# Will this change to a Trainium2 kernel pass its check?

The kernel runs 3 model parts in a row (ditl, santa, persimmon) on the 8 cores of one Trainium2 chip. It is written with Tile and Bass and kept as a source tree under src/, which a build step joins into one file. The check builds it, runs it in the instruction-level simulator with the race detector on, and compares the outputs with a reference. The source before the change passes.

## The change

~~~diff
--- a/src/ditl/layer.py
+++ b/src/ditl/layer.py
@@ -69,6 +69,9 @@
     load_next(env)
     ffn.up(env, m)
     weights.down(env, range(2, 8))
+    santa_weights.up(env, (0, 1))
+    santa_weights.out(env)
+    santa_weights.up(env, (2,))
     ffn.down(env, m)
 def finish(env, cc, slot):
     m = env.ditl
--- a/src/persimmon/keys.py
+++ b/src/persimmon/keys.py
@@ -1,24 +1,19 @@
 from src.common.groups import Groups
-from src.common.section import section
 from src.common.types import BF16
-def unit(env, s, groups, n):
+def units(env, s, ns, banks):
     nc, c = env.nc, env.consts
-    pair = env.stream.get(f"c_k{n // 4}")[:, 2 * (n % 4) : 2 * (n % 4) + 2, :]
-    def matmuls(bank):
-        for i in range(8):
-            last = nc.tensor.transpose(bank.bitcast(BF16)[:, i * 128 : (i + 1) * 128], pair[:, i // 4, (i % 4) * 128 : (i % 4 + 1) * 128], c.ident[:])
-        return last
-    eng, up, copy = ((nc.vector, s.dve, nc.vector.tensor_copy), (nc.scalar, s.act, nc.scalar.copy))[n % 2 and n < 11]
-    groups.run(matmuls, (eng, up, lambda bank: [copy(pair.rearrange("p g f -> p (g f)"), bank.bitcast(BF16))]))
-def free(env, s, ns, banks):
-    kr = [env.stream.get(f"c_k{n // 4}") for n in ns]
-    s.free(s.pe, env.consts.ident, *kr)
-    for up in (s.dve, s.act):
-        s.free(up, *kr, *env.arena.banks(*banks))
-def turn(env, m, ns, which, banks):
-    with section(env, "c_keys", which) as s:
-        groups = Groups(env, s, banks)
-        for n in ns:
-            unit(env, s, groups, n)
-        free(env, s, ns[::4], banks)
+    groups = Groups(env, s, banks)
+    for n in ns:
+        kr = env.stream.get(f"c_k{n // 4}")
+        pair = kr[:, 2 * (n % 4) : 2 * (n % 4) + 2, :]
+        def matmuls(bank):
+            for i in range(8):
+                last = nc.tensor.transpose(bank.bitcast(BF16)[:, i * 128 : (i + 1) * 128], pair[:, i // 4, (i % 4) * 128 : (i % 4 + 1) * 128], c.ident[:])
+            return last
+        eng, up, copy = ((nc.vector, s.dve, nc.vector.tensor_copy), (nc.scalar, s.act, nc.scalar.copy))[n % 2 and n < 11]
+        bank = env.arena.psum[groups.banks[groups.at % len(banks)]]
+        groups.run(matmuls, (eng, up, lambda bank: [copy(pair.rearrange("p g f -> p (g f)"), bank.bitcast(BF16))]))
+        s.free(up, kr, bank)
+        s.free(s.pe, kr)
+    s.free(s.pe, c.ident)
 
--- a/src/persimmon/layer.py
+++ b/src/persimmon/layer.py
@@ -1,5 +1,4 @@
 from src.common import consts, exchange
-from src.common.groups import Groups
 from src.persimmon import keys, ln, out, plan, prepare, proj, scores, softmax, values, weights
 from src.persimmon import rotate as turns
 def load(env):
@@ -8,16 +7,9 @@
 def coefficients(env):
     prepare.coefficients(env, env.persimmon)
     consts.ready_pool(env)
-def turn_keys(env, ns, which, banks=(6, 7, 4, 5)):
-    keys.turn(env, env.persimmon, ns, which, banks)
-def turn_first_keys(env):
-    groups = []
-    def step(s, n):
-        groups or groups.append(Groups(env, s, (4, 5)))
-        keys.unit(env, s, groups[0], n)
-        if n == 3:
-            keys.free(env, s, [n], (4, 5))
-    return step
+def turn_keys(env):
+    units = iter(range(12))
+    return lambda s, n, banks: keys.units(env, s, [next(units) for _ in range(n)], banks)
 def load_projection(env, i):
     weights.projection(env, i)
 def load_values(env, js):
--- a/src/persimmon/weights.py
+++ b/src/persimmon/weights.py
@@ -1,14 +1,14 @@
 def keys(env, js):
     w = env.ins["persimmon_k_past"].rearrange("b h s d -> (b h s d)").rearrange("(g p f) -> p g f", p=128, f=512)
     for j in js:
-        env.stream.load(f"c_k{j}", [128, 8, 512], lambda t, j=j: [(t[:], w[:, 8 * j : 8 * j + 8, :])], slot=12 + j)
+        env.stream.load(f"c_k{j}", [128, 8, 512], lambda t, j=j: [(t[:], w[:, 8 * j : 8 * j + 8, :])], slot=(6, 12, 7)[j])
 def values(env, js):
     w = env.ins["persimmon_v_past"].rearrange("b h s d -> (b h s d)").rearrange("(g p f) -> p g f", p=128, f=512)
     for j in js:
-        env.stream.load(f"c_v{j}", [128, 8, 512], lambda t, j=j: [(t[:], w[:, 8 * j : 8 * j + 8, :])], slot=(8, 0, 1)[j])
+        env.stream.load(f"c_v{j}", [128, 8, 512], lambda t, j=j: [(t[:], w[:, 8 * j : 8 * j + 8, :])], slot=(8, 4, 5)[j])
 def projection(env, i):
     n = "qkv"[i]
     env.stream.load(f"c_w{n}", [128, 16, 256], lambda t: [(t[:], env.ins[f"persimmon_w_{n}"].rearrange("(p k) c -> p k c", k=16))], slot=9 + i)
 def out(env):
-    env.stream.load("c_o", [128, 16, 256], lambda t: [(t[:], env.ins["persimmon_w_o"].rearrange("(k p) c -> p k c", p=128))], slot=10)
+    env.stream.load("c_o", [128, 16, 256], lambda t: [(t[:], env.ins["persimmon_w_o"].rearrange("(k p) c -> p k c", p=128))], slot=13)
 
--- a/src/santa/layer.py
+++ b/src/santa/layer.py
@@ -13,8 +13,6 @@
     nc, m = env.nc, env.santa
     env.pack_b.turn(nc, env.arena.bank(3), env.consts.ident)
     fold.bias(env, m)
-    weights.out(env)
-    persimmon_weights.keys(env, (1, 2))
 def give(cc, slot, m, g, t):
     exchange.scatter(cc, slot, getattr(m, f"zo{g}{t}")[:], getattr(m, f"po{g}{t}")[:], "R (S i) f -> S (R i) f", i=16)
 def attention_half(env):
@@ -34,14 +32,15 @@
         out.load(env, m)
         persimmon.load(env)
         env.stream.behind(m.xt1)
-        weights.up(env, range(4))
-        persimmon.turn_keys(env, range(4, 12), 0)
+        weights.up(env, (3,))
+        warm.up(env, 20, 3)
         qkv.first(env, m)
         products = out.Products(env, m)
         attention.early(env, m, products)
         for t in range(3):
             give(cc, 3 + t, m, 0, t)
         qkv.later(env, m)
+        warm.up(env, 6, 3, 2)
         sums(env, 0, 0, (6, 7))
         attention.late(env, m, products, second(env, 0))
         share(env, cc, 9, 0)
@@ -79,25 +78,24 @@
         share(env, cc, 0, 1)
         stream.sent(m.h21a, m.h21b)
         persimmon.coefficients(env)
-        persimmon_weights.keys(env, (0,))
+        persimmon_weights.keys(env, range(3))
+        for i in range(3):
+            persimmon.load_projection(env, i)
         ffn.up(env, m, 0, 3, b_up)
         stream.pause()
+        persimmon.load_values(env, (0,))
         ditl.finish(env, cc, 2)
+        keys = persimmon.turn_keys(env)
         for part in range(4):
-            ffn.up(env, m, 1, part, b_up)
+            ffn.up(env, m, 1, part, b_up, (lambda s: keys(s, 2, (6, 7))) if part else None)
             stream.pause()
-            if part < 3:
-                persimmon.load_projection(env, part)
-            else:
-                persimmon.load_values(env, (0,))
-            if part in (1, 2):
-                out.add_bias(env, m, part - 1, 6, 2)
-        down(env, cc, 3, 1, 2, 0, persimmon.turn_first_keys(env))
+            (lambda: persimmon.load_values(env, (1,)), lambda: persimmon.load_values(env, (2,)), lambda: persimmon.load_output(env), lambda: None)[part]()
+            if part in (0, 1):
+                out.add_bias(env, m, part, 2, 2)
+        down(env, cc, 3, 1, 2, 0, lambda s, n: keys(s, 1, (4, 5)))
         ditl.store(env, 0, 1)
-        persimmon.load_values(env, (1,))
-        down(env, cc, 4, 1, 0, 1, lambda s, n: ffn.add_up(env, m, s, 1, 2, 4, per.work) if n == 2 else None)
+        down(env, cc, 4, 1, 0, 1, lambda s, n: (lambda: keys(s, 1, (2, 3)), lambda: keys(s, 1, (2, 3)), lambda: ffn.add_up(env, m, s, 1, 2, 4, per.work), lambda: None)[n]())
         ditl.store(env, 2, 3)
-        persimmon.load_values(env, (2,))
         down(env, cc, 5, 1, 1, 0, persimmon.norm(env), [lambda: persimmon.share(env, cc, 6)])
         ditl.store(env, 4, 5, 6, 7)
         ffn.sums(env, m, 1, 0, 2, 4)
@@ -127,7 +125,6 @@
         persimmon.rotate(env)
         exchange.switch(env, persimmon.share_rows(env, cc, 0), *(to_core_0(env, cc, 1 + t, 1, t) for t in (2, 0, 1)))
         store(env, 5, 3, 4)
-        persimmon.load_output(env)
         down(env, cc, 5, 0, 1, 0, persimmon.score(env))
         persimmon.base(env)
         persimmon.maxima(env)
--- a/src/santa/plan.py
+++ b/src/santa/plan.py
@@ -1,7 +1,7 @@
 from src.common.types import BF16, F32, KB
 A = 4 * KB
 T = A + 196 * KB
-SLOTS = [A + (100 + 8 * i) * KB for i in range(12)]
+SLOTS = [A + (100 + 8 * i if i < 12 else 8 * i - 20) * KB for i in range(15)]
 ROWS = lambda at: ([128, 2048], BF16, at)
 TABLE = {
     "wf": ([128, 8, 512], BF16, A + 44 * KB),
@@ -33,7 +33,7 @@
     "mix1": ([128, 2, 384], BF16, A + 2 * KB),
     "pairs32": ([128, 128], F32, A + 27 * KB),
     "pairs16": ([128, 128], BF16, A + 27 * KB + 512),
-    "po00": ROWS(SLOTS[5]), "po01": ROWS(SLOTS[5] + 4 * KB), "po02": ROWS(SLOTS[6]),
+    "po00": ROWS(SLOTS[12]), "po01": ROWS(SLOTS[12] + 4 * KB), "po02": ROWS(SLOTS[6]),
     "po10": ROWS(SLOTS[6] + 4 * KB), "po11": ROWS(SLOTS[9]), "po12": ROWS(SLOTS[9] + 4 * KB),
     "zo00": ROWS(SLOTS[10]), "zo01": ROWS(SLOTS[10] + 4 * KB), "zo02": ROWS(SLOTS[11]),
     "zo10": ROWS(SLOTS[11] + 4 * KB), "zo11": ROWS(SLOTS[8]), "zo12": ROWS(SLOTS[8] + 4 * KB),
@@ -52,6 +52,6 @@
     **{f"part0{t}": ROWS(A + (52 + 4 * t) * KB) for t in range(3)},
     **{f"z{t}": ROWS(A + (64 + 4 * t) * KB) for t in range(3)},
     **{f"y1{t}": ([128, 1024], BF16, A + (10, 24, 0)[t] * KB) for t in range(3)},
-    **{f"y0{t}": ([128, 1024], BF16, SLOTS[3] + 2 * t * KB) for t in range(3)},
+    **{f"y0{t}": ([128, 1024], BF16, SLOTS[14] + 2 * t * KB) for t in range(3)},
 }
 
--- a/src/santa/weights.py
+++ b/src/santa/weights.py
@@ -7,8 +7,8 @@
     env.stream.load("b_o", [128, 2, 2048], lambda t: [(t[:], tiled(env.ins["santa_w_o"], 0, 2))], slot=7)
 def up(env, js):
     for j in js:
-        env.stream.load(f"b_up{j}", [128, 16, 256], lambda t, j=j: [(t[:], tiled(env.ins["santa_w_up"], 0, 16, (256 * j, 256 * j + 256)))], slot=j)
+        env.stream.load(f"b_up{j}", [128, 16, 256], lambda t, j=j: [(t[:], tiled(env.ins["santa_w_up"], 0, 16, (256 * j, 256 * j + 256)))], slot=(4, 5, 13, 14)[j])
 def down(env, js):
     for j in js:
-        env.stream.load(f"b_down{j}", [128, 2, 2048], lambda t, j=j: [(t[:], tiled(env.ins["santa_w_down"], 2 * j, 2))], slot=4 + j)
+        env.stream.load(f"b_down{j}", [128, 2, 2048], lambda t, j=j: [(t[:], tiled(env.ins["santa_w_down"], 2 * j, 2))], slot=j)
 
~~~

## Review

Nothing has been printed yet beyond the change itself. The change moves weight slots in src/santa/weights.py and src/persimmon/weights.py, extends SLOTS in src/santa/plan.py and restructures the key turning in src/persimmon/keys.py. Old code already loaded keys into slots 12 to 14 with SLOTS of 12 entries. Where does the source set and use SLOTS, slot counts and stream?

~~~text
$ grep -rnE 'SLOTS|slots|Stream\(|stream\.(get|load|behind|pause|sent|[a-z_]+)\(' src
src/ditl/layer.py:47:        env.stream.behind(m.xt0, m.xt1)
src/ditl/layer.py:65:    env.stream.behind(m.mix0, m.mix1)
src/ditl/mod.py:20:    nc, c, n, w = env.nc, env.consts, TILES[part], env.stream.get(f"a_mod{part}")
src/ditl/weights.py:4:    env.stream.load(f"a_mod{part}", [128, cols.stop - cols.start], lambda t: [(t[:], env.ins["ditl_w_mod"][:, cols])], slot=(0, 6)[part])
src/ditl/weights.py:5:def rows(env, name, slots, js=None):
src/ditl/weights.py:6:    for j in js if js is not None else range(len(slots)):
src/ditl/weights.py:7:        env.stream.load(f"a_{name}{j}", [128, 4, 1024], lambda t, j=j: [(t[:], tiled(env.ins[f"ditl_w_{name}"], 4 * j, 4))], slot=slots[j])
src/ditl/weights.py:9:    env.stream.load("a_qkv", [128, 3, 8, 128], lambda t: [(t[:, i], env.ins[f"ditl_w_{n}"].rearrange("(p k) c -> p k c", k=8)) for i, n in enumerate("qkv")], slot=2)
src/ditl/weights.py:15:        env.stream.load(f"a_up{j}", [128, 8, 512], lambda t, part=part: [(t[:], tiled(env.ins["ditl_w_up"], 0, 8, part))], slot=(10, 11, 0, 1, 2, 3, 4, 5)[j])
src/ditl/ffn.py:13:            ps, w, hid = a.bank(4 + j % 4), env.stream.get(f"a_up{j}"), hidden(m)[j // 2]
src/ditl/ffn.py:37:            w = env.stream.get(f"a_down{k // 4}")
src/ditl/ffn.py:46:                s.free(s.pe, env.stream.get(f"a_down{k // 4}"))
src/ditl/ffn.py:53:        s.free(s.pe, *hidden(m), m.brow, c.ones, *(env.stream.get(f"a_down{j}") for j in (6, 7)))
src/ditl/qkv.py:15:    nc, a, c, w = env.nc, env.arena, env.consts, env.stream.get("a_qkv")
src/ditl/out.py:16:    ws = [env.stream.get(f"a_o{j}") for j in range(2)]
src/main.py:23:        env.stream = Stream(env)
src/common/stream.py:3:SLOTS = 12
src/common/stream.py:9:        self.sems = [env.tc.alloc_semaphore(f"slot{i}") for i in range(SLOTS + 3)]
src/common/stream.py:30:        at = RING + slot * SLOT if slot < SLOTS else CACHE + (slot - SLOTS) * SLOT
src/santa/layer.py:36:        env.stream.behind(m.xt1)
src/santa/layer.py:50:        env.stream.sent(m.po10, m.po11, m.po12)
src/santa/layer.py:80:        stream.sent(m.h21a, m.h21b)
src/santa/layer.py:84:        stream.pause()
src/santa/layer.py:88:            stream.pause()
src/santa/layer.py:111:    env.stream.sent(part)
src/santa/layer.py:144:        stream.pause()
src/santa/layer.py:146:        stream.close()
src/santa/plan.py:4:SLOTS = [A + (100 + 8 * i) * KB for i in range(12)]
src/santa/plan.py:36:    "po00": ROWS(SLOTS[5]), "po01": ROWS(SLOTS[5] + 4 * KB), "po02": ROWS(SLOTS[6]),
src/santa/plan.py:37:    "po10": ROWS(SLOTS[6] + 4 * KB), "po11": ROWS(SLOTS[9]), "po12": ROWS(SLOTS[9] + 4 * KB),
src/santa/plan.py:38:    "zo00": ROWS(SLOTS[10]), "zo01": ROWS(SLOTS[10] + 4 * KB), "zo02": ROWS(SLOTS[11]),
src/santa/plan.py:39:    "zo10": ROWS(SLOTS[11] + 4 * KB), "zo11": ROWS(SLOTS[8]), "zo12": ROWS(SLOTS[8] + 4 * KB),
src/santa/plan.py:55:    **{f"y0{t}": ([128, 1024], BF16, SLOTS[3] + 2 * t * KB) for t in range(3)},
src/santa/fold.py:14:    nc, wkv, wq = env.nc, env.stream.get("b_kv"), env.stream.get("b_q")
src/santa/fold.py:28:    nc, wkv, wq, ps = env.nc, env.stream.get("b_kv"), env.stream.get("b_q"), env.arena.bank(6)
src/santa/weights.py:7:    env.stream.load("b_o", [128, 2, 2048], lambda t: [(t[:], tiled(env.ins["santa_w_o"], 0, 2))], slot=7)
src/santa/weights.py:10:        env.stream.load(f"b_up{j}", [128, 16, 256], lambda t, j=j: [(t[:], tiled(env.ins["santa_w_up"], 0, 16, (256 * j, 256 * j + 256)))], slot=j)
src/santa/weights.py:13:        env.stream.load(f"b_down{j}", [128, 2, 2048], lambda t, j=j: [(t[:], tiled(env.ins["santa_w_down"], 2 * j, 2))], slot=4 + j)
src/santa/ffn.py:12:    return env.stream.get(f"b_up{n // 2}")[:, k, n % 2 * 128 : n % 2 * 128 + 128]
src/santa/ffn.py:26:        env.stream.go(nc.tensor)
(59 lines in all)
~~~

Line 9 of src/common/stream.py allocates one semaphore per slot for SLOTS + 3 slots, and line 30 puts slots 12 and up at CACHE. How does the stream order a load behind the previous holder of its slot?

~~~text
$ cat -n src/common/stream.py | sed -n '1,80p'
1	from src.common.types import BF16, KB
2	SLOT = 8 * KB
3	SLOTS = 12
4	RING = 104 * KB
5	CACHE = 80 * KB
6	class Stream:
7	    def __init__(self, env):
8	        self.env, self.loads = env, {}
9	        self.sems = [env.tc.alloc_semaphore(f"slot{i}") for i in range(SLOTS + 3)]
10	        self.gate, self.held = env.tc.alloc_semaphore("gate"), 0
11	        self.paused = env.tc.alloc_semaphore("paused")
12	    def behind(self, *sources):
13	        sp = self.env.nc.sync
14	        with self.env.tc.tile_critical(name="behind", done={(self.paused, 1): [t[:] for t in sources]}):
15	            sp.clobber_nop([sp.lower_ap(t[:]) for t in sources])
16	            sp.nop().then_inc(self.paused, 1)
17	    def sent(self, *sources):
18	        self.held += 1
19	        self.behind(*sources)
20	    def pause(self):
21	        self.held += 1
22	        with self.env.tc.tile_critical(name="pause", done={(self.paused, 1): []}):
23	            self.env.nc.sync.wait_ge(self.gate, self.held)
24	            self.env.nc.sync.nop().then_inc(self.paused, 1)
25	    def close(self):
26	        self.behind(*{t.name: t for t in self.loads.values()}.values())
27	    def go(self, engine):
28	        engine.nop().then_inc(self.gate, 1)
29	    def load(self, name, shape, srcs, slot):
30	        at = RING + slot * SLOT if slot < SLOTS else CACHE + (slot - SLOTS) * SLOT
31	        t = self.env.arena.place(f"w_{name}", shape, BF16, at)
32	        parts, done, sem = srcs(t), {}, self.sems[slot]
33	        with self.env.tc.tile_critical(name=f"load_{name}", done=done):
34	            for view, src in parts:
35	                self.env.nc.sync.dma_start(out=view, in_=src).then_inc(sem, 16)
36	            done[(sem, 16 * len(parts))] = [t[:]]
37	        self.loads[name] = t
38	        return t
39	    def get(self, name):
40	        return self.loads[name]
~~~

The stream places each load at a fixed address through arena.place (line 31), then issues its DMAs on nc.sync in a critical section whose done entry counts the semaphore of the slot. The new key turning is passed as a callback to ffn.up and down; the values loads stand outside those calls. Does ffn.up accept a sixth argument called once per section, and where do go, free and PSUM banks stand?

~~~text
$ cat -n src/santa/ffn.py | sed -n '1,80p'
1	from src.common.groups import Groups
2	from src.common.section import section
3	from src.common.types import ACT, ADD
4	from src.santa import config as cfg
5	FIRST, SECOND = [*range(0, 5), *range(8, 13)], [*range(5, 8), *range(13, 16)]
6	def moving(m, g, k):
7	    a, b = tokens(m, g)
8	    return a[:, :, FIRST.index(k), :] if k in FIRST else b[:, :, SECOND.index(k), :]
9	def tokens(m, g):
10	    return ((m.h2s0a, m.h2s0b), (m.h2s1a, m.h2s1b))[g]
11	def weights(env, n, k):
12	    return env.stream.get(f"b_up{n // 2}")[:, k, n % 2 * 128 : n % 2 * 128 + 128]
13	def up_first(env, m, bias):
14	    nc, a = env.nc, env.arena
15	    with section(env, "b_up0", 0) as s:
16	        for ks in (FIRST, SECOND):
17	            for n in range(4):
18	                for k in ks:
19	                    last = nc.tensor.matmul(a.bank(4 + n)[:, 0:384], weights(env, n, k), moving(m, 0, k), start=k == FIRST[0], stop=k == SECOND[-1])
20	                if ks is SECOND:
21	                    nc.scalar.wait_ge(s.pe.sem, s.pe.up(last))
22	                    s.act.up(gelu(env, m, s, 0, n, a.bank(4 + n), bias))
23	                    s.free(s.act, *a.banks(4 + n))
24	                    if n % 2:
25	                        s.free(s.act, getattr(m, f"hid0{n // 2}"))
26	        env.stream.go(nc.tensor)
27	        s.free(s.pe, *tokens(m, 0), *(env.stream.get(f"b_up{j}") for j in range(2)))
28	        s.free(s.act, m.cols)
29	def gelu(env, m, s, g, n, bank, bias):
30	    out = getattr(m, f"hid{g}{n // 2}")[:, n % 2, :].rearrange("p (t s i) -> p s t i", t=3, s=8)
31	    return env.nc.scalar.activation(out, bank[:, 0:384].rearrange("p (s t i) -> p s t i", s=8, t=3), ACT.Gelu_apprx_tanh, bias=m.cols[:, bias + n : bias + n + 1])
32	def up(env, m, g, part, bias, between=None):
33	    nc, a = env.nc, env.arena
34	    with section(env, f"b_up{g}{part}", part % 2) as s:
35	        groups = Groups(env, s, (4, 5))
36	        for n in (2 * part, 2 * part + 1):
37	            def matmuls(bank):
38	                for k in range(cfg.KT):
39	                    last = nc.tensor.matmul(bank[:, 0:384], weights(env, n, k), moving(m, g, k), start=k == 0, stop=k == cfg.KT - 1)
40	                return last
41	            groups.run(matmuls, (nc.scalar, s.act, lambda bank: [gelu(env, m, s, g, n, bank, bias)]))
42	            s.free(s.act, a.psum[4 + n % 2])
43	            if between and n % 2 == 0:
44	                between(s)
45	        if g == 0 and part == 3:
46	            nc.scalar.preload_act_table(ACT.Exp)
47	        env.stream.go(nc.tensor)
48	        s.free(s.pe, *tokens(m, g), env.stream.get(f"b_up{part}"))
49	        s.free(s.act, getattr(m, f"hid{g}{part}"), m.cols)
50	def down(env, m, g, t, which, between=None):
51	    nc, a, hids, part = env.nc, env.arena, [getattr(m, f"hid{g}{i}") for i in range(4)], getattr(m, f"part{g}{t}")
52	    ws = [env.stream.get(f"b_down{j}") for j in range(4)]
53	    with section(env, f"b_down{g}{t}", which) as s:
54	        groups = Groups(env, s, (6, 7))
55	        for nb in range(4):
56	            cols = slice(nb * 512, (nb + 1) * 512)
57	            def matmuls(bank):
58	                for k in range(cfg.HID):
59	                    last = nc.tensor.matmul(bank, hids[k // 2][:, k % 2, t * 128 : (t + 1) * 128], ws[k // 2][:, k % 2, cols], start=k == 0, stop=k == cfg.HID - 1)
60	                return last
61	            groups.run(matmuls, (nc.scalar, s.act, lambda bank: [nc.scalar.copy(part[:, cols], bank)]))
62	            s.free(s.act, a.psum[6 + nb % 2])
63	            out = s.act.n
64	            if between:
65	                between(s, nb)
66	        env.stream.go(nc.tensor)
67	        s.free(s.pe, *hids, *ws)
68	        s.free(s.act, part, at=out)
69	    return part
70	def add_up(env, m, s, g, t, b, stats=None, go=False):
71	    nc, a, z, y, x1 = env.nc, env.arena, getattr(m, f"z{t}"), getattr(m, f"y{g}{t}"), (m.x10, m.x11)[g]
72	    for pair in range(2):
73	        ps, cols = a.bank(b + pair), slice(512 * pair, 512 * pair + 512)
74	        for h in range(2):
75	            at = 512 * (pair + 2 * h)
76	            last = nc.tensor.matmul(ps[64 * h : 64 * h + 64], env.consts.fold[:, 48 * t : 48 * t + 64], z[:, at : at + 512], start=True, stop=True)
77	        if go and pair:
78	            env.stream.go(nc.tensor)
79	        nc.vector.wait_ge(s.pe.sem, s.pe.up(last))
80	        n = s.dve.up(nc.vector.tensor_tensor(out=y[:, cols], in0=ps, in1=x1[:, cols], op=ADD))
~~~

In src/santa/ffn.py, line 44 calls between(s) after the first product group of a part, so the sixth argument exists; lines 26, 47, 66 and 78 give the go counts on the tensor engine. How do Groups.run alternate banks and when does it wait for a bank to be drained?

~~~text
$ cat -n src/common/groups.py | sed -n '1,40p'
1	class Groups:
2	    def __init__(self, env, s, banks):
3	        self.env, self.s, self.banks, self.at = env, s, banks, 0
4	        self.freed = {b: None for b in banks}
5	    def run(self, matmuls, *outs):
6	        b = self.banks[self.at % len(self.banks)]
7	        self.at += 1
8	        for count, n in self.freed[b] or ():
9	            self.env.nc.tensor.wait_ge(count.sem, n)
10	        bank = self.env.arena.bank(b)
11	        n = self.s.pe.up(matmuls(bank))
12	        self.freed[b] = []
13	        for engine, count, f in outs:
14	            engine.wait_ge(self.s.pe.sem, n)
15	            for inst in f(bank):
16	                count.up(inst)
17	            self.freed[b].append((count, count.n))
18	        return bank
~~~

A fresh Groups starts with freed None for each bank, so in its first run on a bank PE waits for no earlier drain; the new keys.units builds one per call, hence two calls in one down section reuse bank 4 (or bank 2) with no wait seen so far. Further hazards: slots 4, 5 and 7 in ditl. What do the loads in src/ditl/layer.py import and follow?

~~~text
$ cat -n src/ditl/layer.py | sed -n '1,80p'
1	from src.common import bias, columns, consts, exchange, tokens, warm
2	from src.common.types import ACT, ALL
3	from src.ditl import attention, ffn, ln, mod, out, plan, qkv, weights
4	from src.santa import weights as santa_weights
5	def start(env):
6	    nc, m = env.nc, env.ditl
7	    nc.scalar.preload_act_table(ACT.Tanh)
8	    mod.load(env, m)
9	    with env.tc.tile_critical(name="a_x", done={(env.loaded, 8 * 16): [m.x[:]]}):
10	        for eng, tiles in ((nc.scalar, (3, 4, 5, 7)), (nc.sync, (0, 1, 2, 6))):
11	            for tile in tiles:
12	                p = tokens.partition(tile)
13	                eng.dma_start(out=m.x[p : p + 16, :], in_=tokens.own_rows(env.ins["ditl_x"], env.pid, tile)).then_inc(env.loaded, 16)
14	    weights.mod(env, 0)
15	    weights.qkv(env)
16	    mod.load_first(env, m)
17	    qkv.load(env, m)
18	    pack = columns.Pack(m.rows)
19	    for name in ("b_mod", "b_up"):
20	        pack.load(nc.sync, name, env.ins["ditl_" + name])
21	    bias.load(nc.sync, m.brow, [env.ins[name][:] for name in ("ditl_b_o", "ditl_b_down")])
22	    mod.load_gates(env, m)
23	    return pack
24	def attention_half(env):
25	    nc, tc = env.nc, env.tc
26	    m = env.ditl = env.arena.table("a", plan.TABLE)
27	    nc.vector.memset(m.v[:], 1.0)
28	    landing = [m.z0[:], m.z1[:], m.xs0[:], m.xs1[:], m.mixes[:]]
29	    with tc.collective(replica_groups=ALL, shared_outs=landing, sems=5) as cc:
30	        pack = start(env)
31	        c = consts.build(env)
32	        mod.silu(env, m)
33	        ln.first(env, m)
34	        exchange.gather(cc, 0, m.z0[:], m.part0[:], "R i f -> S R (i f)")
35	        exchange.gather(cc, 1, m.xs0[:], m.xt0[:], "R p k i -> S p R k i")
36	        exchange.gather(cc, 2, m.xs1[:], m.xt1[:], "R p k i -> S p R k i")
37	        consts.build_rest(env)
38	        qkv.prepare(env, m)
39	        qkv.fold(env, m, 1)
40	        pack.turn(nc, env.arena.bank(7), c.ident)
41	        pack.out(nc, m.bmod[:], "b_mod", "b_up")
42	        consts.build_sums(env)
43	        warm.up(env, 6, 5)
44	        qkv.first(env, m)
45	        attention.early(env, m)
46	        qkv.second(env, m)
47	        env.stream.behind(m.xt0, m.xt1)
48	        weights.mod(env, 1)
49	        weights.out(env)
50	        weights.up(env, range(0, 6))
51	        attention.run(env, m)
52	        exchange.gather(cc, 3, m.z1[:], m.part1[:], "R i f -> S R (i f)")
53	        for g, mix in enumerate((m.mix0, m.mix1)):
54	            exchange.scatter(cc, 4, m.mixes[:, :, g, :], mix[:], "R p (S i) -> S p R i", wait=g == 1, acquire=m.mixes[:])
55	        mod.gate(env, m, 0, 0)
56	        mod.columns(env, m, 1)
57	        warm.up(env, 13, 7, 0)
58	def feed_forward_half(env, load_next):
59	    m = env.ditl
60	    out.run(env, m)
61	    mod.gate(env, m, 1, 0)
62	    warm.up(env, 3, 7, 0)
63	    out.norm_second(env, m)
64	    warm.up(env, 4, 7)
65	    env.stream.behind(m.mix0, m.mix1)
66	    weights.up(env, (6, 7))
67	    weights.down(env, (0, 1))
68	    santa_weights.projections(env)
69	    load_next(env)
70	    ffn.up(env, m)
71	    weights.down(env, range(2, 8))
72	    ffn.down(env, m)
73	def finish(env, cc, slot):
74	    m = env.ditl
75	    exchange.switch(env, exchange.to_core_0(cc, slot, [([env.y0_all[r] for r in range(8)], m.y[:])], [env.y0_all[:, :, :]]))
76	def store(env, *tiles):
77	    for tile in tiles:
78	        p = tokens.partition(tile)
79	        with exchange.on_core_0(env):
80	            rows = env.outs[0][128 * tile : 128 * tile + 128, :].rearrange("(r i) f -> r i f", i=16)
~~~

Still open beside the bank reuse is whether tile_critical itself orders instructions inside one section. The framework's ordering is described in docs/. Which pages say how accesses inside a critical section are ordered, and what the race detector covers?

~~~text
$ grep -rnE 'tile_critical|[Rr]ace detect|race_detect' docs
(library or docs, not printed)
~~~

The grep pointed to docs/trainium-docs/programming-models/02-tile.md lines 118 to 140 on critical bodies and to docs/trainium-docs/memories/02-psum.md line 206 on bank conflicts. santa_weights is already imported at line 4 of src/ditl/layer.py. Does the page say that nothing inside a body is ordered, and how are done entries checked?

~~~text
$ cat -n docs/trainium-docs/programming-models/02-tile.md | sed -n '115,185p'
(library or docs, not printed)
~~~

The page says that Tile adds no waits between a body's instructions and leaves their order to the kernel's waits and drains, which leaves bank 4 in santa's down uncovered by the framework. The ditl feed forward loads a_down through src/ditl/weights.py, and its slots decide whether b_up0, b_up1 and b_o can enter slots 4, 5 and 7 before ffn.down. Which slots do the ditl loads take?

~~~text
$ cat -n src/ditl/weights.py | sed -n '1,30p'
1	from src.common.weights import tiled
2	def mod(env, part):
3	    cols = (slice(0, 2048), slice(2048, 6144))[part]
4	    env.stream.load(f"a_mod{part}", [128, cols.stop - cols.start], lambda t: [(t[:], env.ins["ditl_w_mod"][:, cols])], slot=(0, 6)[part])
5	def rows(env, name, slots, js=None):
6	    for j in js if js is not None else range(len(slots)):
7	        env.stream.load(f"a_{name}{j}", [128, 4, 1024], lambda t, j=j: [(t[:], tiled(env.ins[f"ditl_w_{name}"], 4 * j, 4))], slot=slots[j])
8	def qkv(env):
9	    env.stream.load("a_qkv", [128, 3, 8, 128], lambda t: [(t[:, i], env.ins[f"ditl_w_{n}"].rearrange("(p k) c -> p k c", k=8)) for i, n in enumerate("qkv")], slot=2)
10	def out(env):
11	    rows(env, "o", (8, 9))
12	def up(env, js):
13	    for j in js:
14	        part = (512 * j, 512 * j + 512)
15	        env.stream.load(f"a_up{j}", [128, 8, 512], lambda t, part=part: [(t[:], tiled(env.ins["ditl_w_up"], 0, 8, part))], slot=(10, 11, 0, 1, 2, 3, 4, 5)[j])
16	def down(env, js):
17	    rows(env, "down", (7, 6, 10, 11, 0, 1, 2, 3), js)
~~~

A new hazard: a_down0 takes slot 7 of src/ditl/weights.py, and b_o is now loaded into slot 7 before ditl ffn.down is called. Which function reads a_down0 and the a_up tiles?

~~~text
$ cat -n src/ditl/ffn.py | sed -n '1,70p'
1	from src.common import bias, norm
2	from src.common.section import section
3	from src.common.types import ACT
4	from src.ditl import out
5	from src.santa import fold
6	def hidden(m):
7	    return [getattr(m, f"hid{i}") for i in range(4)]
8	def up(env, m):
9	    nc, a = env.nc, env.arena
10	    with section(env, "a_up") as s:
11	        freed = []
12	        for j in range(8):
13	            ps, w, hid = a.bank(4 + j % 4), env.stream.get(f"a_up{j}"), hidden(m)[j // 2]
14	            if j >= 4:
15	                nc.tensor.wait_ge(s.act.sem, freed[j - 4])
16	            for i in range(4):
17	                for k in range(8):
18	                    last = nc.tensor.matmul(ps[:, i * 128 : (i + 1) * 128], w[:, k, i * 128 : (i + 1) * 128], m.h2[:, k, :], start=k == 0, stop=k == 7)
19	            nc.scalar.wait_ge(s.pe.sem, s.pe.up(last))
20	            s.free(s.pe, w)
21	            for i in range(4):
22	                n = 4 * j + i
23	                s.act.up(nc.scalar.activation(hid[:, n % 8, :], ps[:, i * 128 : (i + 1) * 128], ACT.Gelu_apprx_tanh, bias=m.bmod[:, 48 + n : 49 + n]))
24	            freed.append(s.act.n)
25	            if j >= 4:
26	                s.free(s.act, *a.banks(4 + j % 4))
27	            if j % 2:
28	                s.free(s.act, hid)
29	        s.free(s.pe, m.h2)
30	        s.free(s.act, m.bmod)
31	def down(env, m):
32	    nc, a, c, work = env.nc, env.arena, env.consts, env.santa.work
33	    fold.weights(env, env.santa)
34	    with section(env, "a_down", 1) as s:
35	        banks = [a.bank((0, 1, 5)[i])[:, 0 : cols.stop - cols.start] for i, cols in enumerate(out.PARTS)]
36	        def product(i, k):
37	            w = env.stream.get(f"a_down{k // 4}")
38	            return nc.tensor.matmul(banks[i], hidden(m)[k // 8][:, k % 8, :], w[:, k % 4, out.PARTS[i]], start=False, stop=k == 31)
39	        for i, cols in enumerate(out.PARTS):
40	            bias.start(nc, banks[i], c.ones, m.brow, 1, cols)
41	        for k in range(24):
42	            for i in range(3):
43	                last = product(i, k)
44	            if k % 4 == 3:
45	                s.pe.up(last)
46	                s.free(s.pe, env.stream.get(f"a_down{k // 4}"))
47	        for i, cols in enumerate(out.PARTS):
48	            for k in range(24, 32):
49	                last = product(i, k)
50	            s.pe.up(last)
51	            out.residual(env, m, s, m.y, m.x1, cols, banks[i], m.gate1)
52	            norm.stats(nc, s, m.y[:, cols], work, i)
53	        s.free(s.pe, *hidden(m), m.brow, c.ones, *(env.stream.get(f"a_down{j}") for j in (6, 7)))
54	        s.free(s.dve, m.tmp, m.x1, m.gate1, m.y, work, *a.banks(0, 5))
~~~

In src/ditl/ffn.py, down alone of the two functions reads a_down0 (fetched at line 37, read by the matmul at line 38), and b_o, also slot 7, is now loaded ahead of it, so the bytes are likely b_o's at that read; two faults stand. Which report comes first is open. Which lines of lib/ name a check on reads of memory that belongs to another tensor or is unwritten?

~~~text
$ grep -rnE '[Ss]tale[_ ]?[Rr]ead|StaleRead|another tensor|overwritten by another|UninitializedRead|uninitialized read|UninitRead' lib/concourse
(library or docs, not printed)
~~~

The grep pointed to lib/concourse/bass_interp_rust.pyi line 462, where reads of unwritten bytes or another tensor's bytes raise by default. What exactly does the option cover, and do SBUF tensors placed by hand count?

~~~text
$ cat -n lib/concourse/bass_interp_rust.pyi | sed -n '440,485p'
(library or docs, not printed)
~~~

Lines 461 to 463 of bass_interp_rust.pyi describe check_uninitialized_reads: while it is on, as by default, a read of unwritten bytes, or of bytes that another tensor wrote last, raises. After 02-tile.md line 154, two tensors that alloc_sbuf_tensor_at placed on shared bytes under different names are aliases (not one with an SBTensorHandle built by the kernel); with done=, Tile orders accesses to such aliases as if they overlapped within a single tensor, both in code that is in no body and where a body starts or ends. Do the notes in 02-tile.md near line 323 leave room for the load of b_o to be issued after the a_down section instead?

~~~text
$ cat -n docs/trainium-docs/programming-models/02-tile.md | sed -n '314,328p'
(library or docs, not printed)
~~~

The bytes of a_down0 and b_o, both in slot 7, are decisive. Which error does the check report?

## Verdict

1. The change traces santa_weights.out in src/ditl/layer.py ahead of ffn.down.
2. a_down0 takes slot 7 (src/ditl/weights.py line 17, loaded at layer.py line 67). b_o keeps slot 7 (src/santa/weights.py line 7). src/common/stream.py places both by hand at one address.
3. ffn.up reads a_up tiles; ffn.down reads a_down0 at line 38 of src/ditl/ffn.py. b_o's load is traced after a_down0's load and ahead of that read, so it likely runs between them; with check_uninitialized_reads on, as by default, such a read raises.
4. Second fault: each keys.units call makes a new Groups, whose freed is None for each bank. In the down section, calls with n=1 all take bank 4, then bank 2 in the next down. Transposes of the next unit do not wait for the previous copy: a PSUM race, later in the program than step 3.
5. Closed: slots 4 and 5 hold a_up6 and a_up7, whose last readers are in ffn.up, traced ahead of the loads. santa_weights is imported at line 4.
6. Open: warm.up on bank 3, readers of keys and values. Step 3 weighs most: bad read.

Forecast: bad read.

## The check

~~~text
tile_stack_ditl_santa_persimmon.py: 50 modules, 2055 lines
E   concourse.bass_interp.WorkerFailure: Worker process crashed during simulation: 1 (exit code 1), 2 (exit code 1), 3 (exit code 1), 4 (exit code 1), 5 (exit code 1), 6 (exit code 1), 7 (exit code 1), 8 (exit code 1)
E   Worker 1 raised RuntimeError: Attempt to read data for sbuf tensor timed_kernel/w_a_down0_1327 (id: 89) accessed memory that's potentially conflicting with
E     - timed_kernel/w_b_o_1793 (debug: Some(OpDebugInfo(OpDebugInfoData { op_name: None, tensorizer_id: None, filename: Some("tile_stack_ditl_santa_persimmon.py"), lineno: Some(36), bass_funcname: Some("common_arena__Arena.place"), kernel_name: Some("test_tile_stack_ditl_santa_persimmon:timed_kernel"), 
E    [len(self.mem_ids) = 231]
E   caused by RuntimeError: in instruction I-1861: OpDebugInfo(OpDebugInfoData { op_name: None, tensorizer_id: None, filename: Some("tile_stack_ditl_santa_persimmon.py"), lineno: Some(822), bass_funcname: Some("ditl_ffn__down.<locals>.product"), kernel_name: Some("test_tile_stack_ditl_santa_persimmon:timed_kernel"), 
E   (The other workers' errors are in this exception's `raised`, and on stderr.)
1 failed
~~~

## Finding the cause

The output confirms that a_down0 was read while w_b_o held its bytes, in product of ditl's down. A slot for a_down0 outside slot 7 would keep b_o early; slot 14 overlaps ditl's z1 and bgate. Where are z1, bgate and gate used in src/ditl, and is the last use ahead of line 67 of layer.py?

~~~text
$ grep -rnE '\.bgate|\.z1|\"z|f\"z|def gate|def load_gates|gate\(env|getattr\(m, f\"(z|gate)' src/ditl
src/ditl/layer.py:28:    landing = [m.z0[:], m.z1[:], m.xs0[:], m.xs1[:], m.mixes[:]]
src/ditl/layer.py:52:        exchange.gather(cc, 3, m.z1[:], m.part1[:], "R i f -> S R (i f)")
src/ditl/layer.py:55:        mod.gate(env, m, 0, 0)
src/ditl/layer.py:61:    mod.gate(env, m, 1, 0)
src/ditl/plan.py:45:    "z0": ([8, 2048], BF16, A + 84 * KB),
src/ditl/plan.py:46:    "z1": ([8, 4096], BF16, A + 88 * KB),
src/ditl/mod.py:9:def load_gates(env, m):
src/ditl/mod.py:11:        env.nc.sync.dma_start(out=m.bgate[:, g, :], in_=env.ins["ditl_b_mod"][first : first + 1024].unsqueeze(0))
src/ditl/mod.py:41:    nc, c, n, z = env.nc, env.consts, TILES[1], m.z1
src/ditl/mod.py:53:def gate(env, m, g, which):
src/ditl/mod.py:59:            nc.tensor.matmul(bank, c.ones[0:8, :], m.z1[:, cols], start=True, stop=False)
src/ditl/mod.py:60:            n = s.pe.up(nc.tensor.matmul(bank, c.ones[0:1, :], m.bgate[:, g, half * 512 : (half + 1) * 512], start=False, stop=True))
src/ditl/mod.py:63:        s.free(s.pe, m.z1, m.bgate, c.ones, *a.banks(4, 5))
~~~

Slot 14 spans A+92 KB to A+100 KB after the printed slot formula. Which offsets between 76 KB and 100 KB appear in any source table, so that another tile could be live there while ditl's down reads?

~~~text
$ grep -rnE '(A|T|CACHE|at) ?\+ ?\(?(7[6-9]|8[0-9]|9[0-9])|slot=14|SLOTS\[1[2-4]\]|CACHE|arena\.place' src
src/ditl/plan.py:30:    "brow": ([128, 1024], BF16, A + 76 * KB),
src/ditl/plan.py:44:    "tmp": ([128, 1024], F32, A + 80 * KB),
src/ditl/plan.py:45:    "z0": ([8, 2048], BF16, A + 84 * KB),
src/ditl/plan.py:46:    "z1": ([8, 4096], BF16, A + 88 * KB),
src/ditl/plan.py:47:    "bgate": ([1, 2, 1024], BF16, A + 96 * KB),
src/common/stream.py:5:CACHE = 80 * KB
src/common/stream.py:30:        at = RING + slot * SLOT if slot < SLOTS else CACHE + (slot - SLOTS) * SLOT
src/common/stream.py:31:        t = self.env.arena.place(f"w_{name}", shape, BF16, at)
src/santa/plan.py:36:    "po00": ROWS(SLOTS[12]), "po01": ROWS(SLOTS[12] + 4 * KB), "po02": ROWS(SLOTS[6]),
src/santa/plan.py:55:    **{f"y0{t}": ([128, 1024], BF16, SLOTS[14] + 2 * t * KB) for t in range(3)},
~~~

The first grep answers most of its question: mod.gate reads z1 and bgate and is called at lines 55 and 61 of src/ditl/layer.py, ahead of line 67; mod.py line 41 also names m.z1, and the grep does not show the function around it. The second grep also prints ditl's brow, tmp and z0 at A+76, A+80 and A+84 KB, which end below slot 14, and in santa's plan po00 and po01 in slot 12 and the y0 tiles in slot 14. Does slot 14 for a_down0 cure the read?

The message names a read of w_a_down0 by product in src/ditl/ffn.py down, on bytes last written through w_b_o. src/ditl/weights.py line 17 puts a_down0 in slot 7, loaded at src/ditl/layer.py line 67; src/santa/weights.py line 7 puts b_o in slot 7 too. The change added santa_weights.out(env) ahead of ffn.down(env, m) in src/ditl/layer.py, where before it stood in early, after ffn.down. The order became: load a_down0, load b_o over it, read a_down0. Slot 14 (A+92 KB to A+100 KB) is loaded again with b_up3 in the attention half, after ffn.down in trace order, and overlaps z1 and bgate, which mod.gate reads at line 61 before the load. Moving a_down0 there keeps b_o early.

~~~diff
--- a/src/ditl/weights.py
+++ b/src/ditl/weights.py
@@ -14,5 +14,5 @@
         part = (512 * j, 512 * j + 512)
         env.stream.load(f"a_up{j}", [128, 8, 512], lambda t, part=part: [(t[:], tiled(env.ins["ditl_w_up"], 0, 8, part))], slot=(10, 11, 0, 1, 2, 3, 4, 5)[j])
 def down(env, js):
-    rows(env, "down", (7, 6, 10, 11, 0, 1, 2, 3), js)
+    rows(env, "down", (14, 6, 10, 11, 0, 1, 2, 3), js)
 
~~~

The read of a_down0 likely no longer fails. The run likely stops later with a PsumBankConflict or other RaceCondition in santa's down section, because keys.units makes a new Groups per call and bank 4 is rewritten without a wait for the previous copy.

~~~text
tile_stack_ditl_santa_persimmon.py: 50 modules, 2055 lines
E   concourse.bass_interp.WorkerRaceCondition: Worker process crashed during simulation: 1 (exit code 1), 2 (exit code 1), 3 (exit code 1), 4 (exit code 1), 5 (exit code 1), 6 (exit code 1), 7 (exit code 1), 8 (exit code 1)
E   Worker 1 raised bass_rust.PsumBankConflict: PSUM bank conflict (core 0): PE WRITE(bank4) and the earlier DVE READ(bank4) both use PSUM bank 4, partitions 0-31, and nothing orders them: the earlier instruction is DVE instruction #260 and engine PE is only synchronized with DVE instructions through #259. Two engines may not access one 2048-byte PSUM bank within the same 32-partition quadrant at the same time, reads included and whether or not their bytes overlap (here partitions 0-127 on DVE and 0-127 on PE): the bank is one single-ported RAM per partition and the hardware does not arbitrate. On trn2 the NEFF runs to completion and NRT reports TRAINIUM_NC_ERROR_TYPE_PSUM_COLLISION (NRT_EXEC_COMPLETED_WITH_ERR, code 1004), a colliding read can return corrupted data and a colliding Activation or DVE write is mostly dropped; measured for every pairing of a PE write, an Activation read or write and a DVE read or write in one block, clean across quadrants and across banks. Order the two with a semaphore wait, or put them on different banks. (neuron-cc's scheduler fences such pairs, in a
E   Prior Instruction I-3794 : DVE TensorCopy wait:S[pe0]>=82 out=[dt.bfloat16@timed_kernel/w_c_k1_3249_set+2048:[[4096, 128], [1, 1024]]] in=[dt.bfloat16@bank4_set:[[1024, 128], [1, 1024]]]  update:S[dve0]++1 layer=timed_kernel
E   Current Instruction I-3805 :  PE Matmult out=[dt.bfloat16@bank4_set:[[1024, 128], [1, 128]]] in=[dt.bfloat16@timed_kernel/const_ident_192_set:[[128, 128], [1, 128]], dt.bfloat16@timed_kernel/w_c_k1_3249_set+3072:[[4096, 128], [1, 128]]] start_tensor_calc=True stop_tensor_calc=True is_transpose=True tile_size=(128, 128) tile_position=(0, 0)  layer=timed_kernel
E   Prior READ AP: PhysicalAccessPattern(ap=[[1024, 128], [1, 1024]], offset=0, dtype=dt.bfloat16, dynamic_ap_info=None, memref='bank4', memsetref='bank4_set', shape_register=None, bass_ap=None)
E   Current WRITE AP: PhysicalAccessPattern(ap=[[1024, 128], [1, 128]], offset=0, dtype=dt.bfloat16, dynamic_ap_info=None, memref='bank4', memsetref='bank4_set', shape_register=None, bass_ap=None)
E   Prior Instruction Traceback:
E     File "test_sim_stack_ditl_santa_persimmon.py", line 1161, in test_tile_stack_ditl_santa_persimmon
E       _rtest()
E     File "test_sim_stack_ditl_santa_persimmon.py", line 867, in test_tile_stack_ditl_santa_persimmon
E       _ret = tile_stack_ditl_santa_persimmon_kernel(tc, ins, outs)
E     File "src/main.py:24, in tile_stack_ditl_santa_persimmon_kernel
E       schedule__run(env)
E     File "src/schedule.py:8, in schedule__run
E       santa_layer__up_half(env)
E     File "src/santa/layer.py:95, in santa_layer__up_half
E       santa_layer__down(env, cc, 3, 1, 2, 0, lambda s, n: keys(s, 1, (4, 5)))
E     File "src/santa/layer.py:105, in santa_layer__down
E       part = santa_ffn__down(env, m, g, t, which, between)
E     File "src/santa/ffn.py:65, in santa_ffn__down
E       between(s, nb)
E     File "src/santa/layer.py:95, in <lambda>
E       santa_layer__down(env, cc, 3, 1, 2, 0, lambda s, n: keys(s, 1, (4, 5)))
E     File "src/persimmon/layer.py:12, in <lambda>
E       return lambda s, n, banks: persimmon_keys__units(env, s, [next(units) for _ in range(n)], banks)
E     File "src/persimmon/keys.py:15, in persimmon_keys__units
E       groups.run(matmuls, (eng, up, lambda bank: [copy(pair.rearrange("p g f -> p (g f)"), bank.bitcast(common_types__BF16))]))
E     File "src/common/groups.py:15, in run
E       for inst in f(bank):
E     File "src/persimmon/keys.py:15, in <lambda>
E       groups.run(matmuls, (eng, up, lambda bank: [copy(pair.rearrange("p g f -> p (g f)"), bank.bitcast(common_types__BF16))]))
E   Current Instruction Traceback:
E     File "test_sim_stack_ditl_santa_persimmon.py", line 1161, in test_tile_stack_ditl_santa_persimmon
E       _rtest()
E     File "test_sim_stack_ditl_santa_persimmon.py", line 867, in test_tile_stack_ditl_santa_persimmon
E       _ret = tile_stack_ditl_santa_persimmon_kernel(tc, ins, outs)
E     File "src/main.py:24, in tile_stack_ditl_santa_persimmon_kernel
E       schedule__run(env)
E     File "src/schedule.py:8, in schedule__run
E       santa_layer__up_half(env)
...
E       n = self.s.pe.up(matmuls(bank))
E     File "src/persimmon/keys.py:11, in matmuls
E       last = nc.tensor.transpose(bank.bitcast(common_types__BF16)[:, i * 128 : (i + 1) * 128], pair[:, i // 4, (i % 4) * 128 : (i % 4 + 1) * 128], c.ident[:])
E   (The other workers' errors are in this exception's `raised`, and on stderr.)
1 failed
~~~

The result confirms the second fault of the trace: PE writes bank 4 after the DVE copy of another c_k1 unit with no wait, in the down section of santa line 95. One Groups per section would carry that wait. What do the current lines of src/persimmon/keys.py read, to be changed exactly?

~~~text
$ cat -n src/persimmon/keys.py | sed -n '1,20p'
1	from src.common.groups import Groups
2	from src.common.types import BF16
3	def units(env, s, ns, banks):
4	    nc, c = env.nc, env.consts
5	    groups = Groups(env, s, banks)
6	    for n in ns:
7	        kr = env.stream.get(f"c_k{n // 4}")
8	        pair = kr[:, 2 * (n % 4) : 2 * (n % 4) + 2, :]
9	        def matmuls(bank):
10	            for i in range(8):
11	                last = nc.tensor.transpose(bank.bitcast(BF16)[:, i * 128 : (i + 1) * 128], pair[:, i // 4, (i % 4) * 128 : (i % 4 + 1) * 128], c.ident[:])
12	            return last
13	        eng, up, copy = ((nc.vector, s.dve, nc.vector.tensor_copy), (nc.scalar, s.act, nc.scalar.copy))[n % 2 and n < 11]
14	        bank = env.arena.psum[groups.banks[groups.at % len(banks)]]
15	        groups.run(matmuls, (eng, up, lambda bank: [copy(pair.rearrange("p g f -> p (g f)"), bank.bitcast(BF16))]))
16	        s.free(up, kr, bank)
17	        s.free(s.pe, kr)
18	    s.free(s.pe, c.ident)
~~~

The current turn_keys in src/persimmon/layer.py hands out units from one iterator for every section. Which lines of it must hold one Groups per section?

~~~text
$ cat -n src/persimmon/layer.py | sed -n '1,16p'
1	from src.common import consts, exchange
2	from src.persimmon import keys, ln, out, plan, prepare, proj, scores, softmax, values, weights
3	from src.persimmon import rotate as turns
4	def load(env):
5	    m = env.persimmon = env.arena.table("c", plan.TABLE)
6	    prepare.load(env, m)
7	def coefficients(env):
8	    prepare.coefficients(env, env.persimmon)
9	    consts.ready_pool(env)
10	def turn_keys(env):
11	    units = iter(range(12))
12	    return lambda s, n, banks: keys.units(env, s, [next(units) for _ in range(n)], banks)
13	def load_projection(env, i):
14	    weights.projection(env, i)
15	def load_values(env, js):
16	    weights.values(env, js)
~~~

The two files show it: line 5 of keys.py builds Groups anew per call, while turn_keys keeps nothing but the unit iterator. A dictionary from section to Groups in turn_keys passes one Groups to all its calls in a section. Does this give PE the wait for the earlier copy of bank 4?

The message names a PE transpose write of bank 4 after DVE instruction 260, a copy into w_c_k1 that reads bank 4, with nothing ordering them. Both come from keys.units, called by the lambda of src/santa/layer.py line 95 for each nb in one down section. Line 5 of src/persimmon/keys.py makes a new Groups for each call, and Groups.__init__ sets freed to None for each bank, so run (groups.py lines 8 and 9) emits no PE wait for the previous copy; at starts from 0 in each call, so n=1 always takes the first bank of (4, 5). Tile adds no waits between the instructions of a body. Before the change, turn_first_keys kept one Groups for the section. The same holds for banks (2, 3) in the next down.

~~~diff
--- a/src/persimmon/keys.py
+++ b/src/persimmon/keys.py
@@ -1,8 +1,6 @@
-from src.common.groups import Groups
 from src.common.types import BF16
-def units(env, s, ns, banks):
+def units(env, s, ns, groups):
     nc, c = env.nc, env.consts
-    groups = Groups(env, s, banks)
     for n in ns:
         kr = env.stream.get(f"c_k{n // 4}")
         pair = kr[:, 2 * (n % 4) : 2 * (n % 4) + 2, :]
@@ -11,7 +9,7 @@
                 last = nc.tensor.transpose(bank.bitcast(BF16)[:, i * 128 : (i + 1) * 128], pair[:, i // 4, (i % 4) * 128 : (i % 4 + 1) * 128], c.ident[:])
             return last
         eng, up, copy = ((nc.vector, s.dve, nc.vector.tensor_copy), (nc.scalar, s.act, nc.scalar.copy))[n % 2 and n < 11]
-        bank = env.arena.psum[groups.banks[groups.at % len(banks)]]
+        bank = env.arena.psum[groups.banks[groups.at % len(groups.banks)]]
         groups.run(matmuls, (eng, up, lambda bank: [copy(pair.rearrange("p g f -> p (g f)"), bank.bitcast(BF16))]))
         s.free(up, kr, bank)
         s.free(s.pe, kr)
--- a/src/persimmon/layer.py
+++ b/src/persimmon/layer.py
@@ -1,4 +1,5 @@
 from src.common import consts, exchange
+from src.common.groups import Groups
 from src.persimmon import keys, ln, out, plan, prepare, proj, scores, softmax, values, weights
 from src.persimmon import rotate as turns
 def load(env):
@@ -8,8 +9,8 @@
     prepare.coefficients(env, env.persimmon)
     consts.ready_pool(env)
 def turn_keys(env):
-    units = iter(range(12))
-    return lambda s, n, banks: keys.units(env, s, [next(units) for _ in range(n)], banks)
+    units, groups = iter(range(12)), {}
+    return lambda s, n, banks: keys.units(env, s, [next(units) for _ in range(n)], groups.setdefault(s, Groups(env, s, banks)))
 def load_projection(env, i):
     weights.projection(env, i)
 def load_values(env, js):
~~~

The conflict on bank 4 goes, since the calls of one section alternate their banks and PE waits for the copy that last read the bank. The whole check likely passes; what lies behind this point of the run has not been seen yet.

~~~text
tile_stack_ditl_santa_persimmon.py: 50 modules, 2054 lines
Relative error of output 0 in the simulator: 2.409e-03
Relative error of output 1 in the simulator: 4.859e-03
Relative error of output 2 in the simulator: 5.126e-03
1 passed
~~~

The fix was run again with one part left out at a time (lines of the changed kernel):
- src/ditl/weights.py:17: needed; without it: E   concourse.bass_interp.WorkerFailure: Worker process crashed during simulation: 1 (exit code 1), 2 (exit code 1), 3 (exit code 1), 4 (exit code 1), 5 (exit code 1), 6 (exit code 1), 7 (exit code 1)
- src/persimmon/keys.py:1: not needed, the check passes without it.
- src/persimmon/keys.py:3: needed; without it: E   NameError: name 'groups' is not defined
- src/persimmon/keys.py:5: needed; without it: E   NameError: name 'banks' is not defined
- src/persimmon/keys.py:14: needed; without it: E   NameError: name 'banks' is not defined
- src/persimmon/layer.py:2: needed; without it: E   NameError: name 'Groups' is not defined
- src/persimmon/layer.py:11: needed; without it: E   AttributeError: 'tuple' object has no attribute 'banks'

What is left of the fix, which passes:

~~~diff
--- a/src/ditl/weights.py
+++ b/src/ditl/weights.py
@@ -14,5 +14,5 @@
         part = (512 * j, 512 * j + 512)
         env.stream.load(f"a_up{j}", [128, 8, 512], lambda t, part=part: [(t[:], tiled(env.ins["ditl_w_up"], 0, 8, part))], slot=(10, 11, 0, 1, 2, 3, 4, 5)[j])
 def down(env, js):
-    rows(env, "down", (7, 6, 10, 11, 0, 1, 2, 3), js)
+    rows(env, "down", (14, 6, 10, 11, 0, 1, 2, 3), js)
 
--- a/src/persimmon/keys.py
+++ b/src/persimmon/keys.py
@@ -1,8 +1,7 @@
 from src.common.groups import Groups
 from src.common.types import BF16
-def units(env, s, ns, banks):
+def units(env, s, ns, groups):
     nc, c = env.nc, env.consts
-    groups = Groups(env, s, banks)
     for n in ns:
         kr = env.stream.get(f"c_k{n // 4}")
         pair = kr[:, 2 * (n % 4) : 2 * (n % 4) + 2, :]
@@ -11,7 +10,7 @@
                 last = nc.tensor.transpose(bank.bitcast(BF16)[:, i * 128 : (i + 1) * 128], pair[:, i // 4, (i % 4) * 128 : (i % 4 + 1) * 128], c.ident[:])
             return last
         eng, up, copy = ((nc.vector, s.dve, nc.vector.tensor_copy), (nc.scalar, s.act, nc.scalar.copy))[n % 2 and n < 11]
-        bank = env.arena.psum[groups.banks[groups.at % len(banks)]]
+        bank = env.arena.psum[groups.banks[groups.at % len(groups.banks)]]
         groups.run(matmuls, (eng, up, lambda bank: [copy(pair.rearrange("p g f -> p (g f)"), bank.bitcast(BF16))]))
         s.free(up, kr, bank)
         s.free(s.pe, kr)
--- a/src/persimmon/layer.py
+++ b/src/persimmon/layer.py
@@ -1,4 +1,5 @@
 from src.common import consts, exchange
+from src.common.groups import Groups
 from src.persimmon import keys, ln, out, plan, prepare, proj, scores, softmax, values, weights
 from src.persimmon import rotate as turns
 def load(env):
@@ -8,8 +9,8 @@
     prepare.coefficients(env, env.persimmon)
     consts.ready_pool(env)
 def turn_keys(env):
-    units = iter(range(12))
-    return lambda s, n, banks: keys.units(env, s, [next(units) for _ in range(n)], banks)
+    units, groups = iter(range(12)), {}
+    return lambda s, n, banks: keys.units(env, s, [next(units) for _ in range(n)], groups.setdefault(s, Groups(env, s, banks)))
 def load_projection(env, i):
     weights.projection(env, i)
 def load_values(env, js):
~~~

## Why

The change traces santa_weights.out ahead of ffn.down in src/ditl/layer.py. a_down0 and b_o both took slot 7, and b_o's load overwrote a_down0 before product in src/ditl/ffn.py read it. The first run names w_a_down0 and w_b_o; with a_down0 in slot 14 that report was gone, and with slot 7 back the workers crashed again. The run with the slot patch alone stopped at a PsumBankConflict on bank 4: keys.units in src/persimmon/keys.py built a new Groups per call, so a PE transpose had no wait for the earlier DVE copy. With one Groups per section the check passed.

In these runs a_down0 was read intact where it took slot 14, and one Groups shared by a down section's key-turning calls held, while one per call conflicted.

Read before the verdict: src/common/stream.py:1-80, src/santa/ffn.py:1-80, src/common/groups.py:1-40, src/ditl/layer.py:1-80, docs/trainium-docs/programming-models/02-tile.md:115-185, src/ditl/weights.py:1-30, src/ditl/ffn.py:1-70, lib/concourse/bass_interp_rust.pyi:440-485, docs/trainium-docs/programming-models/02-tile.md:314-328.
